# Will this change to a Trainium2 kernel pass its check?

The kernel runs 3 model parts in a row (vitl, musicgen, llama1b) on the 8 cores of one Trainium2 chip. It is written with Tile and Bass and kept as a source tree under src/, which a build step joins into one file. The check builds it, runs it in the instruction-level simulator with the race detector on, and compares the outputs with a reference. The source before the change passes.

## The change

~~~diff
--- a/src/common/consts.py
+++ b/src/common/consts.py
@@ -4,6 +4,7 @@
     def __init__(self, k):
         place = lambda name, shape, dtype=BF16: k.arena.place("const", name, shape, dtype)
         self.ident = place("ident", [128, 128])
+        self.eye24 = self.ident[0:OWN, 0:OWN]
         self.mask = place("mask", [TILE, TILE])
         self.sel = place("sel", [TILE, 2, OWN])
         self.sel12 = place("sel12", [TILE, 12])
--- a/src/common/owner.py
+++ b/src/common/owner.py
@@ -3,12 +3,17 @@
 from src.common.warm import OWN as OWN_WARM
 from src.common.warm import warm
 LR = (LEFT, RIGHT)
-def sum_rows(k, s, w, residual):
-    nc = k.nc
-    banks = [k.banks.of(w.h, 0, i)[0:OWN, :] for i in (0, 1)]
-    for bank, cols in zip(banks, LR):
-        for i, (lhsT, rows) in enumerate(residual):
-            nc.tensor.matmul(bank, lhsT=lhsT, rhs=rows[:, cols], start=i == 0, stop=False)
+def row_banks(k, w):
+    return [k.banks.of(w.h, 0, i)[0:OWN, :] for i in (0, 1)]
+def open_sums(k, name, w, residual):
+    with k.section(name) as s:
+        for bank, cols in zip(row_banks(k, w), LR):
+            for i, (lhsT, rows) in enumerate(residual):
+                ins = k.nc.tensor.matmul(bank, lhsT=lhsT, rhs=rows[:, cols], start=i == 0, stop=False)
+        s.pe(ins)
+        s.until(s.pe, k.banks.of(w.h, 0, 0), k.banks.of(w.h, 0, 1), *k.tensors_of(*(x for pair in residual for x in pair)))
+def sum_rows(k, s, w):
+    nc, banks = k.nc, row_banks(k, w)
     if OWN_WARM[w.h]:
         warm(k, s, k.banks.of(w.h, 1, 0), OWN_WARM[w.h])
         s.until(s.pe, k.banks.of(w.h, 1, 0))
@@ -25,37 +30,47 @@
         a = s.act(nc.scalar.activation(out=top[:, LR[i]], in_=banks[i], func=F.Copy))
     s.ends(s.act, top)
     return a
+def low_part(k, s, w, out, banks):
+    for bank, cols in zip(banks, LR):
+        s.dve(k.nc.vector.tensor_tensor(out=w.low[:, cols], in0=bank, in1=out[:, cols], op=A.subtract))
+    s.until(s.dve, w.low, out)
+    return s.dve.n
 def own_norm(k, s, w, out, banks, eps, low):
     nc, m = k.nc, w.moments
+    act, dve, pool = s.act, s.dve, s.pool
     nc.vector.wait_ge(s.pe.sem, s.pe.n)
-    stat = s.dve(nc.vector.bn_stats(out=m.raw[0:OWN, 0, :], in_=banks[0]))
-    pe, act, dve = s.pe, s.act, s.dve
-    top = top_part(k, s, out, banks, lambda i: (pe.sem, pe.n) if i else (dve.sem, stat))
+    stat = dve(nc.vector.bn_stats(out=m.raw[0:OWN, 0, :], in_=banks[0]))
+    pe = s.pe.sem, s.pe.n
+    top = top_part(k, s, out, banks, lambda i: pe if i else (dve.sem, stat))
     nc.vector.wait_ge(act.sem, top - 1)
-    s.dve(nc.vector.bn_stats(out=m.raw[0:OWN, 1, :], in_=banks[1]))
+    dve(nc.vector.bn_stats(out=m.raw[0:OWN, 1, :], in_=banks[1]))
     r, b = scales(k, s, m, OWN, eps)
+    norm = dict(func=F.Identity, bias=m.rs[0:OWN, 1:2], scale=m.rs[0:OWN, 0:1])
     if w.h:
-        nc.scalar.wait_ge(s.pool.sem, b)
-        s.act(nc.scalar.activation(out=w.yn[:, LEFT], in_=banks[0], func=F.Identity, bias=m.rs[0:OWN, 1:2], scale=m.rs[0:OWN, 0:1]))
-    else:
-        nc.vector.wait_ge(s.pool.sem, r)
-        nc.vector.wait_ge(act.sem, top)
-        s.dve(nc.vector.tensor_scalar(out=w.yn[:, LEFT], in0=banks[0], scalar1=m.mv[0:OWN, 0:1], scalar2=m.rs[0:OWN, 0:1], op0=A.subtract, op1=A.mult))
-        s.ends(s.dve, w.yn)
-        nc.scalar.wait_ge(s.pool.sem, b)
-    a = s.act(nc.scalar.activation(out=w.yn[:, RIGHT], in_=banks[1], func=F.Identity, bias=m.rs[0:OWN, 1:2], scale=m.rs[0:OWN, 0:1]))
-    s.ends(s.act, w.yn)
+        if low:
+            nc.vector.wait_ge(act.sem, top)
+            nc.scalar.wait_ge(dve.sem, low_part(k, s, w, out, banks))
+        nc.scalar.wait_ge(pool.sem, b)
+        for bank, cols in zip(banks, LR):
+            act(nc.scalar.activation(out=w.yn[:, cols], in_=bank, **norm))
+        s.ends(act, w.yn)
+        return
+    nc.vector.wait_ge(pool.sem, r)
+    nc.vector.wait_ge(act.sem, top)
+    dve(nc.vector.tensor_scalar(out=w.yn[:, LEFT], in0=banks[0], scalar1=m.mv[0:OWN, 0:1], scalar2=m.rs[0:OWN, 0:1], op0=A.subtract, op1=A.mult))
+    s.ends(dve, w.yn)
+    nc.scalar.wait_ge(pool.sem, b)
+    a = act(nc.scalar.activation(out=w.yn[:, RIGHT], in_=banks[1], **norm))
+    s.ends(act, w.yn)
     if low:
         nc.vector.wait_ge(act.sem, a)
-        s.dve(nc.vector.tensor_tensor(out=w.low[:, LEFT], in0=banks[0], in1=out[:, LEFT], op=A.subtract))
-        s.dve(nc.vector.tensor_tensor(out=w.low[:, RIGHT], in0=banks[1], in1=out[:, RIGHT], op=A.subtract))
-def own(k, name, w, residual, eps=None, low=False, out=None):
-    out = w.top if out is None else out
+        low_part(k, s, w, out, banks)
+def own(k, name, w, out, eps=None, low=False):
     with k.section(name) as s:
-        banks = sum_rows(k, s, w, residual)
+        banks = sum_rows(k, s, w)
         if eps is None:
-            pe, n = s.pe, s.pe.n
-            top_part(k, s, out, banks, lambda i: (pe.sem, n))
+            pe = s.pe.sem, s.pe.n
+            top_part(k, s, out, banks, lambda i: pe)
         else:
             own_norm(k, s, w, out, banks, eps, low)
             s.until(s.dve, *w.moments.all())
@@ -64,6 +79,4 @@
         for count in (s.act, s.dve):
             s.until(count, k.banks.of(w.h, 0, 0), k.banks.of(w.h, 0, 1))
         s.until(s.pe, *w.recv, k.consts.sel)
-        s.until(s.dve, *([w.low, out] if low else []))
-        s.until(s.pe, *k.tensors_of(*(x for pair in residual for x in pair), but=[out, w.low] if low else [out]))
 
--- a/src/common/warm.py
+++ b/src/common/warm.py
@@ -1,4 +1,4 @@
-OWN, MIX, FLIP = (0, 6), (0, 0), (8, 0)
+OWN, MIX, FLIP = (0, 0), (0, 0), (4, 0)
 def warm(k, s, bank, n):
     zero = k.consts.zero
     if n:
--- a/src/llama1b/gate.py
+++ b/src/llama1b/gate.py
@@ -3,14 +3,17 @@
 from src.llama1b.config import ROWS
 def gate(k, p):
     nc = k.nc
-    r = p.scale[:, 2:3]
     with k.section("llama_gate") as s:
         for i in range(16):
             for w, b in ((p.gate, 2), (p.up, 0)):
                 for h, cols in enumerate((LEFT, RIGHT)):
                     ins = nc.tensor.matmul(k.banks[b + h][0:ROWS, :], lhsT=p.hT[:, i, :], rhs=w[i // 4][:, i % 4, cols], start=i == 0, stop=i == 15)
-        n = s.pe(ins)
-        nc.scalar.wait_ge(s.pe.sem, n)
+        s.pe(ins)
+        s.until(s.pe, p.hT, *p.gate, *p.up, *k.banks.t[0:4])
+def hidden(k, p):
+    nc = k.nc
+    r = p.scale[:, 2:3]
+    with k.section("llama_hidden") as s:
         for h, cols in enumerate((LEFT, RIGHT)):
             a = s.act(nc.scalar.activation(out=p.act[:, cols], in_=k.banks[2 + h][0:ROWS, :], func=F.Silu, bias=0.0, scale=r))
             nc.vector.wait_ge(s.act.sem, a)
@@ -23,7 +26,7 @@
             n = s.pe(ins)
             nc.vector.wait_ge(s.pe.sem, n)
             s.dve(nc.vector.tensor_copy(out=p.hidT[:, 4 * h : 4 * h + 4, :].rearrange("p m t -> p (m t)"), in_=b[:, 0 : 4 * ROWS]))
-        s.until(s.pe, p.hT, p.hid, *p.gate, *p.up, k.consts.ident)
+        s.until(s.pe, p.hid, k.consts.ident)
         s.until(s.act, p.scale)
         s.until(s.dve, p.act, p.hidT, p.scale, *k.banks.t[0:4])
 
--- a/src/musicgen/own.py
+++ b/src/musicgen/own.py
@@ -1,12 +1,14 @@
-from src.common.owner import own
+from src.common.owner import open_sums, own
 from src.musicgen.config import EPS
-def after_attention(k, p, h, before):
-    w = k.half[h]
-    own(k, f"mg_own{h}", w, [(k.consts.ident[0:24, 0:24], before)], EPS, low=True)
+def open_input(k, p, h, rows):
+    open_sums(k, f"mg_open{h}", k.half[h], [(k.consts.eye24, rows)])
+def open_rows(k, name, h):
+    w, eye = k.half[h], k.consts.eye24
+    open_sums(k, f"mg_open_{name}{h}", w, [(eye, w.top), (eye, w.low)])
+def after_attention(k, p, h):
+    own(k, f"mg_own{h}", k.half[h], k.half[h].top, EPS, low=True)
 def after_cross(k, p, h):
-    w, eye = k.half[h], k.consts.ident[0:24, 0:24]
-    own(k, f"mg_own_cross{h}", w, [(eye, w.top), (eye, w.low)], EPS, low=True)
+    own(k, f"mg_own_cross{h}", k.half[h], k.half[h].top, EPS, low=True)
 def result(k, p, h):
-    w, eye = k.half[h], k.consts.ident[0:24, 0:24]
-    own(k, f"mg_out{h}", w, [(eye, w.top), (eye, w.low)])
+    own(k, f"mg_out{h}", k.half[h], k.half[h].top)
 
--- a/src/schedule.py
+++ b/src/schedule.py
@@ -41,92 +41,109 @@
     first, second = k.half
     x, llama = k.x, l.loads()
     enter(k, v, m, l, llama)
-    for w in k.half:
-        vitl_attn.rows(k, v, w.h)
-        vitl_attn.mix(k, v, w.h)
-        x.scatter_half(w)
+    vitl_attn.rows(k, v, 0)
+    vitl_attn.mix(k, v, 0)
+    x.scatter_half(first)
+    vitl_attn.rows(k, v, 1)
+    vitl_own.open_attention(k, v, 0)
     fold.products(k, "vitl_fold", [vitl_mlp.products(v)], 3)
+    mg_prepare.source(k, m)
     v.vec.widen()
     m.vec.widen()
     fold.biases(k, "vitl_fold_out", [vitl_mlp.products(v)], 3)
+    vitl_own.after_attention(k, v, 0)
+    x.normed(first)
     vitl_mlp.prepare(k, v)
-    for w in k.half:
-        vitl_own.after_attention(k, v, w.h)
-        x.normed(w)
+    fold.products(k, "mg_fold", mg_prepare.products(m), 3)
+    fold.biases(k, "mg_fold_out", mg_prepare.products(m), 3)
+    vitl_attn.mix(k, v, 1)
+    x.scatter_half(second)
     consts.preload(k, F.Sigmoid)
-    fold.products(k, "mg_fold", mg_prepare.products(m), 7)
-    k.stream.pump(m.loads()[9:], "mg_load_mlp", behind=[second.norm])
+    vitl_own.open_attention(k, v, 1)
+    k.stream.pump(m.loads()[9:10], "mg_load_up", behind=second.recv)
     vitl_mlp.up(k, v, 0)
+    vitl_own.after_attention(k, v, 1)
+    x.normed(second)
     vitl_mlp.down(k, v, 0)
     x.scatter_half(first)
-    fold.biases(k, "mg_fold_out", mg_prepare.products(m), 7)
     mg_prepare.scale(k, m, "wq", "g_a")
+    vitl_own.open_result(k, v, 0)
+    vitl_own.result(k, v, 0)
+    x.normed(first)
     vitl_mlp.up(k, v, 1)
     mg_prepare.scale(k, m, "wk", "g_a")
     vitl_mlp.down(k, v, 1)
     x.scatter_half(second)
     mg_prepare.scale(k, m, "wv", "g_a")
-    for w in k.half:
-        vitl_own.result(k, v, w.h)
-        x.normed(w)
     consts.preload(k, F.Exp)
-    mg_prepare.source(k, m)
+    k.stream.pump(m.loads()[10:] + llama[0:1], "mg_load_down", behind=second.recv)
+    mg_attn.heads(k, m, 0)
+    vitl_own.open_result(k, v, 1)
+    mg_attn.rows(k, m, 0)
+    vitl_own.result(k, v, 1)
+    x.normed(second)
+    mg_attn.mix(k, m, 0)
+    x.scatter_half(first)
     for w in k.half:
         x.result(w, v.y[w.h], w.rows, 6)
-    k.stream.pump(llama[0:2], "llama_load0", behind=[second.norm])
-    mg_attn.heads(k, m, 0)
-    mg_attn.rows(k, m, 0)
+    mg_own.open_input(k, m, 0, v.y[0])
     mg_attn.heads(k, m, 1)
-    mg_attn.mix(k, m, 0)
-    x.scatter_half(first)
+    mg_own.after_attention(k, m, 0)
+    x.normed(first)
     mg_attn.rows(k, m, 1)
     fold.products(k, "mg_fold_m", mg_prepare.later_products(m), 3)
     fold.biases(k, "mg_fold_m_out", mg_prepare.later_products(m), 3)
     mg_prepare.scale(k, m, "cq", "g_c")
     mg_attn.mix(k, m, 1)
     x.scatter_half(second)
-    for w in k.half:
-        mg_own.after_attention(k, m, w.h, v.y[w.h])
-        x.normed(w)
-    k.stream.pump(llama[2:4], "llama_load2", behind=[second.norm])
+    k.stream.pump(llama[1:3], "llama_load1", behind=second.recv)
     mg_cross.query(k, m, 0)
+    mg_own.open_input(k, m, 1, v.y[1])
     mg_cross.rows(k, m, 0)
-    mg_cross.query(k, m, 1)
+    mg_own.after_attention(k, m, 1)
+    x.normed(second)
     mg_cross.mix(k, m, 0)
     x.scatter_half(first)
+    mg_own.open_rows(k, "cross", 0)
+    mg_prepare.scale(k, m, "up", "g_m")
+    store(k, outs[0], 0, first.rows)
+    mg_own.after_cross(k, m, 0)
+    x.normed(first)
+    mg_cross.query(k, m, 1)
     mg_cross.rows(k, m, 1)
-    mg_prepare.scale(k, m, "up", "g_m")
+    store(k, outs[0], 1, second.rows)
     mg_cross.mix(k, m, 1)
     x.scatter_half(second)
-    store(k, outs[0], 0, first.rows)
-    store(k, outs[0], 1, second.rows)
-    for w in k.half:
-        mg_own.after_cross(k, m, w.h)
-        x.normed(w)
     consts.preload(k, F.Gelu_apprx_tanh)
-    k.stream.pump(llama[4:6], "llama_load4", behind=[second.norm])
+    mg_own.open_rows(k, "cross", 1)
+    k.stream.pump(llama[3:5], "llama_load3", behind=second.recv)
     mg_mlp.up(k, m, 0)
+    mg_own.after_cross(k, m, 1)
+    x.normed(second)
     mg_mlp.down(k, m, 0)
     x.scatter_half(first)
-    mg_mlp.up(k, m, 1)
     l.vec.widen()
+    mg_own.open_rows(k, "out", 0)
     mg_own.result(k, m, 0)
     x.result(first, first.top, first.rows1, 4)
+    mg_mlp.up(k, m, 1)
     mg_mlp.down(k, m, 1)
     x.scatter_half(second)
+    mg_own.open_rows(k, "out", 1)
     consts.preload(k, F.Silu)
     llama_rows.pick(k, l)
-    k.stream.pump(llama[6:12], "llama_load6", behind=[first.rows1])
+    k.stream.pump(llama[5:12], "llama_load5", behind=[first.rows1])
     llama_rows.flip(k, l)
     store(k, outs[1], 0, first.rows1)
     llama_rows.scale(k, l)
     llama_gate.gate(k, l)
     mg_own.result(k, m, 1)
     x.result(second, second.top, second.rows1, 4)
-    store(k, outs[1], 1, second.rows1)
+    llama_gate.hidden(k, l)
     for q in (0, 1):
         llama_down.down(k, l, q)
         x.scatter(q, l.send[q], l.recv[q])
+    store(k, outs[1], 1, second.rows1)
     for q in (0, 1):
         llama_down.own(k, l, q)
         x.gather(6 + q, l.y[q][:], l.all[:, q, :])
--- a/src/vitl/own.py
+++ b/src/vitl/own.py
@@ -1,10 +1,13 @@
-from src.common.owner import own
+from src.common.owner import open_sums, own
 from src.musicgen.config import EPS as NEXT_EPS
 from src.vitl.config import EPS
+def open_attention(k, p, h):
+    open_sums(k, f"vitl_open{h}", k.half[h], [(k.consts.eye24, p.xown[h]), (k.consts.ones[:], p.bo)])
 def after_attention(k, p, h):
-    eye, ones = k.consts.ident[0:24, 0:24], k.consts.ones[:]
-    own(k, f"vitl_own{h}", k.half[h], [(eye, p.xown[h]), (ones, p.bo)], EPS, low=True)
+    own(k, f"vitl_own{h}", k.half[h], k.half[h].top, EPS, low=True)
+def open_result(k, p, h):
+    w, eye = k.half[h], k.consts.eye24
+    open_sums(k, f"vitl_open_out{h}", w, [(eye, w.top), (eye, w.low), (k.consts.ones[:], p.bdown)])
 def result(k, p, h):
-    w, eye = k.half[h], k.consts.ident[0:24, 0:24]
-    own(k, f"vitl_out{h}", w, [(eye, w.top), (eye, w.low), (k.consts.ones[:], p.bdown)], NEXT_EPS, out=p.y[h])
+    own(k, f"vitl_out{h}", k.half[h], p.y[h], NEXT_EPS)
 
~~~

## Review

The change splits the owner sums of src/common/owner.py into an opening section and a closing section and reorders src/schedule.py. The first question is which files src/ holds and how they are named.

~~~text
$ wc -l src/*
    1 src/NAME
    1 src/__init__.py
  206 src/build.py
    1 src/common/__init__.py
   50 src/common/arena.py
   12 src/common/banks.py
   52 src/common/consts.py
   46 src/common/core.py
   30 src/common/exchange.py
   26 src/common/flip.py
   32 src/common/fold.py
   51 src/common/mix.py
   11 src/common/mlp.py
   20 src/common/norm.py
   15 src/common/ops.py
   68 src/common/owner.py
   16 src/common/project.py
   40 src/common/softmax.py
   33 src/common/stream.py
   51 src/common/vectors.py
    7 src/common/warm.py
   22 src/common/work.py
    1 src/llama1b/__init__.py
    3 src/llama1b/config.py
   37 src/llama1b/down.py
   28 src/llama1b/gate.py
   31 src/llama1b/plan.py
   36 src/llama1b/rows.py
   16 src/main.py
    1 src/musicgen/__init__.py
   26 src/musicgen/attn.py
    2 src/musicgen/config.py
   23 src/musicgen/cross.py
   19 src/musicgen/mlp.py
   11 src/musicgen/own.py
   28 src/musicgen/plan.py
   25 src/musicgen/prepare.py
  152 src/schedule.py
    1 src/vitl/__init__.py
   12 src/vitl/attn.py
    2 src/vitl/config.py
   65 src/vitl/enter.py
   34 src/vitl/mlp.py
    9 src/vitl/own.py
   32 src/vitl/plan.py
 1385 total
~~~

The listing named 45 entries with 1385 lines in total, with src/schedule.py at 152 lines. The next question is what the unchanged schedule holds, in particular the order of sections and the pumps of the load stream.

~~~text
$ cat -n src/schedule.py | sed -n '1,80p'
1	import concourse.bass as bass
2	from concourse import mybir
3	from src.common import consts, fold
4	from src.common.core import Core
5	from src.common.exchange import Exchange
6	from src.common.ops import BF16, F
7	from src.common.stream import Stream
8	from src.common.work import Half
9	from src.llama1b import down as llama_down
10	from src.llama1b import gate as llama_gate
11	from src.llama1b import rows as llama_rows
12	from src.llama1b.plan import Plan as LlamaPlan
13	from src.musicgen import attn as mg_attn
14	from src.musicgen import cross as mg_cross
15	from src.musicgen import mlp as mg_mlp
16	from src.musicgen import own as mg_own
17	from src.musicgen import prepare as mg_prepare
18	from src.musicgen.plan import Plan as MgPlan
19	from src.vitl import attn as vitl_attn
20	from src.vitl import enter as vitl_enter
21	from src.vitl import mlp as vitl_mlp
22	from src.vitl import own as vitl_own
23	from src.vitl.plan import Plan as VitlPlan
24	E = mybir.EngineType
25	def store(k, out, h, rows):
26	    for t in (0, 1):
27	        at = 96 * (2 * h + t)
28	        k.nc.sync.dma_start(out=out[at : at + 96, :], in_=rows[:, t, :])
29	def run(tc, ins, outs):
30	    k = Core(tc, ins, outs)
31	    k.ds = bass.ds
32	    k.stream = Stream(k)
33	    k.half = [Half(k, h) for h in (0, 1)]
34	    k.flipT = [k.arena.place("flipT", f"flipT{t}", [128, 768], BF16) for t in (0, 1)]
35	    v, m, l = VitlPlan(k), MgPlan(k), LlamaPlan(k)
36	    k.x = Exchange(k, [t for w in k.half for t in (*w.recv, w.norm, w.rows, w.rows1)])
37	    with tc.manual_schedule(engines={E.Activation, E.DVE, E.Pool, E.SP}):
38	        stages(k, v, m, l, outs)
39	    k.x.close()
40	def stages(k, v, m, l, outs):
41	    first, second = k.half
42	    x, llama = k.x, l.loads()
43	    enter(k, v, m, l, llama)
44	    for w in k.half:
45	        vitl_attn.rows(k, v, w.h)
46	        vitl_attn.mix(k, v, w.h)
47	        x.scatter_half(w)
48	    fold.products(k, "vitl_fold", [vitl_mlp.products(v)], 3)
49	    v.vec.widen()
50	    m.vec.widen()
51	    fold.biases(k, "vitl_fold_out", [vitl_mlp.products(v)], 3)
52	    vitl_mlp.prepare(k, v)
53	    for w in k.half:
54	        vitl_own.after_attention(k, v, w.h)
55	        x.normed(w)
56	    consts.preload(k, F.Sigmoid)
57	    fold.products(k, "mg_fold", mg_prepare.products(m), 7)
58	    k.stream.pump(m.loads()[9:], "mg_load_mlp", behind=[second.norm])
59	    vitl_mlp.up(k, v, 0)
60	    vitl_mlp.down(k, v, 0)
61	    x.scatter_half(first)
62	    fold.biases(k, "mg_fold_out", mg_prepare.products(m), 7)
63	    mg_prepare.scale(k, m, "wq", "g_a")
64	    vitl_mlp.up(k, v, 1)
65	    mg_prepare.scale(k, m, "wk", "g_a")
66	    vitl_mlp.down(k, v, 1)
67	    x.scatter_half(second)
68	    mg_prepare.scale(k, m, "wv", "g_a")
69	    for w in k.half:
70	        vitl_own.result(k, v, w.h)
71	        x.normed(w)
72	    consts.preload(k, F.Exp)
73	    mg_prepare.source(k, m)
74	    for w in k.half:
75	        x.result(w, v.y[w.h], w.rows, 6)
76	    k.stream.pump(llama[0:2], "llama_load0", behind=[second.norm])
77	    mg_attn.heads(k, m, 0)
78	    mg_attn.rows(k, m, 0)
79	    mg_attn.heads(k, m, 1)
80	    mg_attn.mix(k, m, 0)
~~~

Owner sums use banks.of with a half and an index. The question is which PSUM banks banks.of returns for each half, since an open sum now stays live across other sections.

~~~text
$ cat -n src/common/banks.py | sed -n '1,12p'
1	from src.common.ops import BF16, F32
2	class Banks:
3	    def __init__(self, nc):
4	        self.t = [nc.alloc_psum_tensor(f"bank{i}", [128, 512], F32) for i in range(8)]
5	    def of(self, half, tile, i):
6	        return self.t[4 * half + 2 * tile + i]
7	    def half(self, half):
8	        return self.t[4 * half : 4 * half + 4]
9	    def __getitem__(self, i):
10	        return self.t[i]
11	def b16(bank):
12	    return bank[:].bitcast(BF16)
~~~

Banks.of gives banks 0 and 1 for half 0 and banks 4 and 5 for half 1 as owner banks. Hazards named: (a) banks left open between open_sums and own, (b) p.bo read before v.vec.widen, (c) moved source and fold memory, (d) recv held by pumps. The question here is where bo, xown and y lie.

~~~text
$ cat -n src/vitl/plan.py | sed -n '1,32p'
1	from src.common.norm import Moments
2	from src.common.ops import BF16, F32, OWN
3	from src.common.vectors import Columns, Vectors, over_channels
4	class Plan:
5	    def __init__(self, k):
6	        a, ins = k.arena, k.ins
7	        i = self.ins = {n.removeprefix("vitl_"): ins[n] for n in ins if n.startswith("vitl_")}
8	        self.wq, self.wk, self.wv = (a.place(f"vitl_{n}", f"vitl_{n}", [128, 8, 128], BF16) for n in ("wq", "wk", "wv"))
9	        self.wo = a.place("vitl_wo", "vitl_wo", [128, 1024], BF16)
10	        self.up = a.place("vitl_up", "vitl_up", [128, 8, 512], BF16)
11	        self.down = a.place("vitl_down", "vitl_down", [128, 4, 1024], BF16)
12	        entry = lambda name, shape, dtype=BF16: a.place("vitl_entry", name, shape, dtype)
13	        self.x = [entry(f"x{c}", [128, 1024]) for c in range(3)]
14	        self.n = [entry(f"xn{c}", [128, 1024]) for c in range(3)]
15	        self.hT = entry("xT", [128, 8, 384])
16	        self.xown = [entry(f"xown{h}", [OWN, 1024]) for h in (0, 1)]
17	        self.y = [a.place("vitl_entry", f"vitl_y{h}", [OWN, 1024], BF16, at=2048 * h) for h in (0, 1)]
18	        self.bo, self.bdown = entry("vitl_bo", [1, 1024]), entry("vitl_bdown", [1, 1024])
19	        self.gate = [a.place("flipT", f"vitl_gate{t}", [128, 192], F32, at=1536 * t) for t in (0, 1)]
20	        self.moments = [Moments(k, "vitl_entry", f"mx{c}") for c in range(3)]
21	        c = over_channels
22	        self.first = Vectors(k, "vitl", [("g_a", c(i["g_a"][:])), ("b_a", c(i["b_a"][:]))])
23	        self.vec = Vectors(k, "vitl_m", [("g_m", c(i["g_m"][:])), ("b_m", c(i["b_m"][:]))])
24	        self.cols = Columns(k, "vitl", [(n, i[b][:].unsqueeze(0)) for n, b in (("bq", "b_q"), ("bk", "b_k"), ("bv", "b_v"), ("bup", "b_up"))])
25	        self.bup = a.place("const", "vitl_up_bias", [128, 4], F32)
26	        self.bgate = a.place("const", "vitl_gate_bias", [128, 4], F32)
27	    def loads(self):
28	        i = self.ins
29	        t = lambda n: i[n][:, :].rearrange("(p j) e -> p j e", j=8)
30	        return [(self.wk, t("w_k")), (self.wq, t("w_q")), (self.wv, t("w_v")), (self.wo, i["w_o"][:, :]), (self.up, t("w_up")),
31	                (self.bo, i["b_o"][:].unsqueeze(0)), (self.down, i["w_down"][:, :].rearrange("(m p) e -> p m e", p=128)),
32	                (self.bdown, i["b_down"][:].unsqueeze(0))]
~~~

The question is how Vectors.load and Vectors.widen write the bias rows, for hazard (b).

~~~text
$ cat -n src/common/vectors.py | sed -n '1,51p'
1	from src.common.ops import BF16, F32
2	class Vectors:
3	    def __init__(self, k, layer, spec):
4	        self.k, self.layer, self.spec = k, layer, spec
5	        width = sum(src.shape[1] for _, src in spec)
6	        self.raw = k.arena.place("const", f"{layer}_raw", [128, width], BF16)
7	        self.wide = k.arena.place("const", f"{layer}_wide", [128, width], F32)
8	        self.at, n = {}, 0
9	        for name, src in spec:
10	            self.at[name] = slice(n, n + src.shape[1])
11	            n += src.shape[1]
12	    def load(self, engine):
13	        for name, src in self.spec:
14	            engine.dma_start(out=self.raw[:, self.at[name]], in_=src, allow_slow_non_contiguous=True)
15	    def widen(self):
16	        with self.k.section(f"{self.layer}_widen") as s:
17	            s.dve(self.k.nc.vector.tensor_copy(out=self.wide[:], in_=self.raw[:]))
18	            s.until(s.dve, self.raw, self.wide)
19	    def __getitem__(self, name):
20	        return self.wide[:, self.at[name]]
21	    def bf16(self, name):
22	        return self.raw[:, self.at[name]]
23	def over_channels(src):
24	    return src.rearrange("(p j) -> p j", j=8)
25	class Columns:
26	    def __init__(self, k, layer, spec):
27	        self.k, self.layer, self.spec = k, layer, spec
28	        width = sum(src.shape[1] for _, src in spec)
29	        self.row = k.arena.place("vitl_entry", f"{layer}_row", [1, width], BF16)
30	        self.wide = k.arena.place("const", f"{layer}_columns", [128, width // 128], F32)
31	        self.at, n = {}, 0
32	        for name, src in spec:
33	            self.at[name] = slice(n, n + src.shape[1])
34	            n += src.shape[1]
35	    def load(self, engine):
36	        for name, src in self.spec:
37	            engine.dma_start(out=self.row[:, self.at[name]], in_=src)
38	    def spread(self, bank):
39	        k, nc = self.k, self.k.nc
40	        n = self.wide.shape[1]
41	        with k.section(f"{self.layer}_columns") as s:
42	            for i in range(n):
43	                ins = nc.tensor.matmul(k.banks[bank][:, i : i + 1], lhsT=self.row[:, 128 * i : 128 * i + 128], rhs=k.consts.ones[:, 0:1], start=True, stop=True)
44	            p = s.pe(ins)
45	            nc.vector.wait_ge(s.pe.sem, p)
46	            s.dve(nc.vector.tensor_copy(out=self.wide[:], in_=k.banks[bank][:, 0:n]))
47	            s.until(s.pe, self.row, k.consts.ones)
48	            s.until(s.dve, self.wide, k.banks[bank])
49	    def __getitem__(self, name):
50	        at = self.at[name]
51	        return self.wide[:, at.start // 128 : at.stop // 128]
~~~

For hazards (a) and (c), fold.products (vitl_fold) and fold.biases (vitl_fold_out) run with number 3 while sums are open in banks 0 and 1. The question is which banks and tiles fold writes.

~~~text
$ cat -n src/common/fold.py | sed -n '1,32p'
1	from src.common.ops import A, group
2	def products(k, name, parts, bank):
3	    bank = k.banks[bank]
4	    with k.section(name) as s:
5	        col = 0
6	        for weights, vec, bias, out, more in parts:
7	            for w in weights:
8	                for m in range(w.shape[2] // 128):
9	                    group(k, s, bank[:, col : col + 1], [(w[:, j, 128 * m : 128 * m + 128], vec.bf16(bias)[:, j : j + 1]) for j in range(8)])
10	                    col += 1
11	            s.until(s.pe, *weights, vec.raw)
12	        s.until(s.pe, bank)
13	def biases(k, name, parts, bank):
14	    nc, bank, col = k.nc, k.banks[bank], 0
15	    with k.section(name) as s:
16	        for weights, vec, bias, out, more in parts:
17	            src = bank[:, col : col + out.shape[1]]
18	            col += out.shape[1]
19	            if more is None:
20	                s.dve(nc.vector.tensor_copy(out=out[:], in_=src))
21	            else:
22	                s.dve(nc.vector.tensor_tensor(out=out[:], in0=src, in1=more, op=A.add))
23	                s.until(s.dve, *k.tensors_of(more))
24	            s.ends(s.dve, out)
25	        s.until(s.dve, bank)
26	def scale(k, name, weights, vec, gain):
27	    with k.section(name) as s:
28	        for w in weights:
29	            for j in range(8):
30	                s.dve(k.nc.vector.tensor_scalar(out=w[:, j, :], in0=w[:, j, :], scalar1=vec[gain][:, j : j + 1], scalar2=None, op0=A.mult))
31	            s.ends(s.dve, w)
32	        s.until(s.dve, vec.wide)
~~~

For hazard (c), mg_prepare.source moves from after the vitl results to before both widens, in a stretch with open banks 0 and 1. The question is what source, scale and products read and write.

~~~text
$ cat -n src/musicgen/prepare.py | sed -n '1,25p'
1	from src.common.banks import b16
2	from src.common import fold
3	from src.common.ops import F, group
4	def source(k, p):
5	    nc, bank = k.nc, k.banks[3]
6	    with k.section("mg_source") as s:
7	        b = b16(bank)
8	        for j in range(6):
9	            n = s.pe(nc.tensor.transpose(b[:, 128 * j : 128 * j + 128], p.mem[:, j::6], k.consts.ident[:]))
10	        nc.scalar.wait_ge(s.pe.sem, n)
11	        n = s.act(nc.scalar.activation(out=p.memT[:].rearrange("p j t -> p (j t)"), in_=b[:, 0:768], func=F.Copy))
12	        nc.tensor.wait_ge(s.act.sem, n)
13	        group(k, s, bank[:, 0:128], [(p.ck[:, j, :], p.memT[:, j, :]) for j in range(6)])
14	        n = group(k, s, bank[:, 128:256], [(p.memT[:, j, :], p.cv[:, j, :]) for j in range(6)])
15	        nc.vector.wait_ge(s.pe.sem, n)
16	        s.dve(nc.vector.tensor_copy(out=p.kT[:], in_=bank[:, 0:128]))
17	        s.dve(nc.vector.tensor_copy(out=p.v[:], in_=bank[:, 128:256]))
18	        s.dve(nc.vector.memset(p.zero[:], 0.0))
19	        s.rest(p.mem, p.memT, p.ck, p.cv, p.kT, p.v, p.zero, k.consts.ident, bank)
20	def products(p):
21	    return [([p.wq, p.wk, p.wv], p.vec, "b_a", p.bias, None), ([p.cq], p.vec, "b_c", p.cbias, None)]
22	def later_products(p):
23	    return [([p.up], p.vec, "b_m", p.ubias, None)]
24	def scale(k, p, name, gain):
25	    fold.scale(k, f"mg_scale_{name}", [getattr(p, name)], p.vec, gain)
~~~

The ViT-L plan showed bo loaded as a plain row outside the widened vectors, which answers (b), and source writes bank 3, the same number that fold uses. For (a), mlp.up of half 0 runs while half 1 sums are open, and prepare runs between the first own and the others. The question is which banks ViT-L's mlp code uses.

~~~text
$ cat -n src/vitl/mlp.py | sed -n '1,34p'
1	from src.common.flip import flip_half, flipped
2	from src.common import fold
3	from src.common.mlp import down_half, up_half
4	from src.common.ops import A, F
5	from src.vitl.config import GATE
6	def products(p):
7	    return [p.up], p.vec, "b_m", p.bup, p.cols["bup"]
8	def prepare(k, p):
9	    with k.section("vitl_gate_bias") as s:
10	        s.dve(k.nc.vector.tensor_scalar(out=p.bgate[:], in0=p.bup[:], scalar1=GATE, scalar2=None, op0=A.mult))
11	        s.until(s.dve, p.bup, p.bgate)
12	    fold.scale(k, "vitl_scale", [p.up], p.vec, "g_m")
13	def up(k, p, h):
14	    w, nc, freed = k.half[h], k.nc, {}
15	    with k.section(f"vitl_up{h}") as s:
16	        flip_half(k, s, w)
17	        flipped(k, s, w)
18	        def act(s, w, m, bank):
19	            gate = p.gate[m % 2]
20	            nc.scalar.wait_ge(s.pe.sem, s.pe.n)
21	            if m >= 2:
22	                nc.scalar.wait_ge(s.dve.sem, freed[m - 2])
23	            n = s.act(nc.scalar.activation(out=gate[:], in_=bank, func=F.Sigmoid, bias=p.bgate[:, m : m + 1], scale=GATE))
24	            nc.vector.wait_ge(s.act.sem, n)
25	            freed[m] = s.dve(nc.vector.scalar_tensor_tensor(out=w.hidT[:, m, :], in0=bank, scalar=p.bup[:, m : m + 1], in1=gate[:], op0=A.add, op1=A.mult))
26	        up_half(k, s, w, p.up, act)
27	        s.ends(s.dve, w.hidT)
28	        s.until(s.pe, p.up)
29	        s.until(s.act, p.bgate)
30	        s.until(s.dve, p.bup, *p.gate, *k.banks.half(h))
31	def down(k, p, h):
32	    w = k.half[h]
33	    with k.section(f"vitl_down{h}") as s:
34	        down_half(k, s, w, p.down)
~~~

For (a), ViT-L mlp.up ends on the banks of its own half. Lines 16 and 17 of ViT-L mlp.py call flip_half and flipped for the half. The question for (a) is which banks src/common/flip.py uses with its warm matmuls, now 4 in number for half 0.

~~~text
$ cat -n src/common/flip.py | sed -n '1,26p'
1	from src.common.banks import b16
2	from src.common.ops import F, TILE, tile
3	from src.common.warm import FLIP, warm
4	def flip_half(k, s, w):
5	    nc = k.nc
6	    warm(k, s, k.banks.of(w.h, 0, 0), FLIP[w.h])
7	    for t in (0, 1):
8	        bank = b16(k.banks.of(w.h, t, 0))
9	        for j in range(8):
10	            ins = nc.tensor.transpose(bank[:, TILE * j : TILE * j + TILE], w.norm[:, t, j::8], k.consts.ident[0:TILE, 0:TILE])
11	        n = s.pe(ins)
12	        src = bank[:, 0 : 8 * TILE].rearrange("p (j i) -> p j i", i=TILE)
13	        if t == 0:
14	            nc.vector.wait_ge(s.pe.sem, n)
15	            s.dve(nc.vector.tensor_copy(out=w.hT[:, :, tile(t)], in_=src))
16	        else:
17	            nc.scalar.wait_ge(s.pe.sem, n)
18	            s.act(nc.scalar.activation(out=w.hT[:, :, tile(t)], in_=src, func=F.Copy))
19	    s.until(s.pe, w.norm, k.consts.ident)
20	    s.ends(s.dve, w.hT, k.banks.of(w.h, 0, 0))
21	    s.ends(s.act, w.hT, k.banks.of(w.h, 1, 0))
22	def flipped(k, s, w):
23	    if s.act.n:
24	        k.nc.tensor.wait_ge(s.dve.sem, s.dve.n)
25	        k.nc.tensor.wait_ge(s.act.sem, s.act.n)
26	    s.until(s.pe, w.hT)
~~~

For (a), MusicGen heads of half 1 and rows of half 0 run between opening and closing sums of the other half. The question is which banks src/common/mix.py takes.

~~~text
$ cat -n src/common/mix.py | sed -n '1,51p'
1	from src.common.banks import b16
2	from src.common.ops import A, F, LEFT, RIGHT, TILE, tile
3	from src.common.warm import MIX, warm
4	def mix_half(k, s, w, values, wo, bias):
5	    nc, b = k.nc, w
6	    flipped, mixed = {}, {}
7	    for t in (0, 1):
8	        flipped[t] = flip_rows(k, s, w, t, values(t))
9	    warm(k, s, k.banks.of(w.h, 0, 1), MIX[w.h])
10	    for t in (0, 1):
11	        nc.tensor.wait_ge(*flipped[t])
12	        bank, vs = k.banks.of(w.h, t, 1), values(t)
13	        for head in (0, 1):
14	            r = slice(64 * head, 64 * head + 64)
15	            for i, (v, n) in enumerate(vs):
16	                col = (head * len(vs) + i) * TILE
17	                ins = nc.tensor.matmul(bank[r, 0:TILE], lhsT=v[0:n, r], rhs=k.flipT[t][0:n, col : col + TILE], start=i == 0, stop=i == len(vs) - 1)
18	        m = s.pe(ins)
19	        nc.vector.wait_ge(s.pe.sem, m)
20	        mixed[t] = s.dve(nc.vector.tensor_scalar(out=w.mixT[:, tile(t)], in0=bank[:, 0:TILE], scalar1=bias, scalar2=None, op0=A.add))
21	    for t in (0, 1):
22	        nc.tensor.wait_ge(s.dve.sem, mixed[t])
23	        send_tile(k, s, w, t, [(w.mixT[:, tile(t)], wo[:])])
24	    s.until(s.pe, *b.probs, *k.flipT, w.mixT, wo, k.consts.ident)
25	    s.until(s.dve, *k.tensors_of(bias))
26	def flip_rows(k, s, w, t, vs):
27	    nc, b = k.nc, w
28	    bank, n = b16(k.banks.of(w.h, t, 0)), vs[0][1]
29	    for head in (0, 1):
30	        for i in range(len(vs)):
31	            col = (head * len(vs) + i) * TILE
32	            ins = nc.tensor.transpose(bank[0:n, col : col + TILE], b.probs[t][:, head, n * i : n * i + n], k.consts.ident[0:TILE, 0:TILE])
33	    p, cols = s.pe(ins), 2 * len(vs) * TILE
34	    if t == 0:
35	        nc.scalar.wait_ge(s.pe.sem, p)
36	        return s.act.sem, s.act(nc.scalar.activation(out=k.flipT[t][0:n, 0:cols], in_=bank[0:n, 0:cols], func=F.Copy))
37	    nc.vector.wait_ge(s.pe.sem, p)
38	    return s.dve.sem, s.dve(nc.vector.tensor_copy(out=k.flipT[t][0:n, 0:cols], in_=bank[0:n, 0:cols]))
39	def send_tile(k, s, w, t, pairs):
40	    nc = k.nc
41	    left, right = k.banks.of(w.h, t, 0), k.banks.of(w.h, t, 1)
42	    for bank, cols in ((left, LEFT), (right, RIGHT)):
43	        for i, (lhsT, rhs) in enumerate(pairs):
44	            ins = nc.tensor.matmul(bank[0:TILE, :], lhsT=lhsT, rhs=rhs[:, cols], start=i == 0, stop=i == len(pairs) - 1)
45	        n = s.pe(ins)
46	    nc.scalar.wait_ge(s.pe.sem, n - 1)
47	    s.act(nc.scalar.activation(out=w.send[t][:, LEFT], in_=left[0:TILE, :], func=F.Copy))
48	    nc.vector.wait_ge(s.pe.sem, n)
49	    s.dve(nc.vector.tensor_copy(out=w.send[t][:, RIGHT], in_=right[0:TILE, :]))
50	    s.ends(s.act, w.send[t], left)
51	    s.ends(s.dve, w.send[t], right)
~~~

source writes bank 3, columns 0 to 255 among them, between vitl_fold and vitl_fold_out, an overwrite of weight for (c). Both fold.products and source write through a group helper imported from src/common/ops.py. The question for (c) is whether group starts each accumulation afresh, so that source overwrites rather than adds, and what OWN is.

~~~text
$ cat -n src/common/ops.py | sed -n '1,15p'
1	from concourse import mybir
2	BF16, F32 = mybir.dt.bfloat16, mybir.dt.float32
3	A = mybir.AluOpType
4	F = mybir.ActivationFunctionType
5	X = mybir.AxisListType.X
6	TILE = 96
7	HALF = 2 * TILE
8	OWN = 2 * 12
9	LEFT, RIGHT = slice(0, 512), slice(512, 1024)
10	def tile(t):
11	    return slice(TILE * t, TILE * t + TILE)
12	def group(k, s, out, pairs):
13	    for i, (lhsT, rhs) in enumerate(pairs):
14	        ins = k.nc.tensor.matmul(out, lhsT=lhsT, rhs=rhs, start=i == 0, stop=i == len(pairs) - 1)
15	    return s.pe(ins)
~~~

group uses start at i 0, so source overwrites bank 3. The question for (a) is which banks softmax rows use.

~~~text
$ cat -n src/common/softmax.py | sed -n '1,40p'
1	from src.common.ops import A, F, TILE, X, tile
2	def scores(k, s, w, t, keys, causal):
3	    nc = k.nc
4	    for head in (0, 1):
5	        bank, r, at = k.banks.of(w.h, t, head), slice(64 * head, 64 * head + 64), 0
6	        for kT, n in keys:
7	            last = at + n == sum(n for _, n in keys)
8	            ins = nc.tensor.matmul(bank[0:TILE, at : at + n], lhsT=w.qT[r, tile(t)], rhs=kT[r, 0:n], start=at == 0, stop=last and not causal)
9	            at += n
10	        if causal:
11	            ins = nc.tensor.matmul(bank[0:TILE, at - TILE : at], lhsT=k.consts.ident[0:TILE, 0:TILE], rhs=k.consts.mask[:], start=False, stop=True)
12	        s.pe(ins)
13	    return at
14	def softmax_half(k, s, w, keys, causal=False):
15	    nc, b = k.nc, w
16	    width, peak, exp = {}, {}, {}
17	    for t in (0, 1):
18	        width[t] = scores(k, s, w, t, keys(t), causal)
19	        scored = s.pe.n
20	        for head in (0, 1):
21	            nc.vector.wait_ge(s.pe.sem, scored - 1 + head)
22	            peak[t, head] = s.dve(nc.vector.tensor_reduce(out=b.peak[t][:, head : head + 1], in_=k.banks.of(w.h, t, head)[0:TILE, 0 : width[t]],
23	                                                          axis=X, op=A.max, negate=True))
24	    for t in (0, 1):
25	        for head in (0, 1):
26	            nc.scalar.wait_ge(s.dve.sem, peak[t, head])
27	            exp[t] = s.act(nc.scalar.activation(out=b.probs[t][:, head, 0 : width[t]], in_=k.banks.of(w.h, t, head)[0:TILE, 0 : width[t]], func=F.Exp,
28	                                                bias=b.peak[t][:, head : head + 1], scale=1.0, accum_out=b.total[t][:, head : head + 1]))
29	    for t in (0, 1):
30	        nc.vector.wait_ge(s.act.sem, exp[t])
31	        r = s.dve(nc.vector.reciprocal(out=b.inv[t][:], in_=b.total[t][:]))
32	        nc.vector.wait_ge(s.dve.sem, r)
33	        for head in (0, 1):
34	            p = b.probs[t][:, head, 0 : width[t]]
35	            s.dve(nc.vector.tensor_scalar(out=p, in0=p, scalar1=b.inv[t][:, head : head + 1], scalar2=None, op0=A.mult))
36	        s.ends(s.dve, b.probs[t], b.total[t], b.inv[t])
37	    s.until(s.act, *b.peak, *k.banks.half(w.h))
38	    s.until(s.pe, w.qT)
39	    if causal:
40	        s.until(s.pe, k.consts.ident, k.consts.mask)
~~~

The softmax lines take banks.of(w.h, t, head), the banks of their own half. The forecast rests on bank 3 between src/schedule.py's vitl_fold and vitl_fold_out. Does the check of the changed kernel end with outputs that differ from the reference?

## Verdict

1. The change splits owner sums into open and close sections and reorders src/schedule.py. It also puts mg_prepare.source between vitl_fold and vitl_fold_out.
2. Before, those folds (schedule.py 48 and 51) had two widens between them, which touch no bank (vectors.py 15-18). source ran at line 73.
3. fold.products with 3 leaves the ViT-L up products in bank 3, columns 0 to 3 (bup has 4 columns, vitl/plan.py 25). source uses the same bank 3 (prepare.py 5): transposes, then group into columns 0:128 and 128:256, each with start at i == 0 (ops.py 14).
4. source is written between the two folds, so biases likely reads what source left in those columns. p.bup becomes MusicGen keys plus cols["bup"]; prepare turns it into bgate, and vitl up uses both. This fires without a race: the values are finite and wrong, likely beyond tolerance.
5. Open sums: flip, mix and softmax use banks of their own half; source and the folds use bank 3, outside owner banks 0, 1, 4 and 5. Closed on these lines; project.py, common/mlp.py, llama1b/rows.py and cross rows were not read in full.
6. bo is a loaded row, not a widened vector (vitl/plan.py 18, 31). Closed.
7. Pumps held by second.recv stay open. They weigh less.

Forecast: wrong values.

## The check

~~~text
tile_stack_vitl_musicgen_llama1b.py: 38 modules, 1252 lines
Relative error of output 0 in the simulator: 6.654e-01
Relative error of output 1 in the simulator: 8.438e-01
Relative error of output 2 in the simulator: 8.451e-01
E   AssertionError: relative error 6.653699e-01 > 2e-2 in output 0
E   assert 0.6653698718989873 < 0.02
1 failed
~~~

## Finding the cause

The check failed with relative errors 6.654e-01, 8.438e-01 and 8.451e-01 in outputs 0, 1 and 2 against a limit of 2e-2, and no race or deadlock was printed. The question is the exact order of the fold lines and mg_prepare.source in the changed schedule.

~~~text
$ cat -n src/schedule.py | sed -n '40,76p'
40	def stages(k, v, m, l, outs):
41	    first, second = k.half
42	    x, llama = k.x, l.loads()
43	    enter(k, v, m, l, llama)
44	    vitl_attn.rows(k, v, 0)
45	    vitl_attn.mix(k, v, 0)
46	    x.scatter_half(first)
47	    vitl_attn.rows(k, v, 1)
48	    vitl_own.open_attention(k, v, 0)
49	    fold.products(k, "vitl_fold", [vitl_mlp.products(v)], 3)
50	    mg_prepare.source(k, m)
51	    v.vec.widen()
52	    m.vec.widen()
53	    fold.biases(k, "vitl_fold_out", [vitl_mlp.products(v)], 3)
54	    vitl_own.after_attention(k, v, 0)
55	    x.normed(first)
56	    vitl_mlp.prepare(k, v)
57	    fold.products(k, "mg_fold", mg_prepare.products(m), 3)
58	    fold.biases(k, "mg_fold_out", mg_prepare.products(m), 3)
59	    vitl_attn.mix(k, v, 1)
60	    x.scatter_half(second)
61	    consts.preload(k, F.Sigmoid)
62	    vitl_own.open_attention(k, v, 1)
63	    k.stream.pump(m.loads()[9:10], "mg_load_up", behind=second.recv)
64	    vitl_mlp.up(k, v, 0)
65	    vitl_own.after_attention(k, v, 1)
66	    x.normed(second)
67	    vitl_mlp.down(k, v, 0)
68	    x.scatter_half(first)
69	    mg_prepare.scale(k, m, "wq", "g_a")
70	    vitl_own.open_result(k, v, 0)
71	    vitl_own.result(k, v, 0)
72	    x.normed(first)
73	    vitl_mlp.up(k, v, 1)
74	    mg_prepare.scale(k, m, "wk", "g_a")
75	    vitl_mlp.down(k, v, 1)
76	    x.scatter_half(second)
~~~

The read showed mg_prepare.source at line 50, between products at 49 and biases at 53, all on bank 3. The question is whether project.py, left unread so far, takes banks of another half while sums are open.

~~~text
$ grep -rnE bank src/common/project.py
3:    nc, bank = k.nc, k.banks.of(w.h, 0, 1)
4:    n = group(k, s, bank[:, 0:192], [(wq[:, j, :], hT(j)) for j in range(8)])
6:        n = group(k, s, bank[:, 192:384], [(wk[:, j, :], hT(j)) for j in range(8)])
8:    s.dve(nc.vector.tensor_scalar(out=w.qT[:], in0=bank[:, 0:192], scalar1=bq, scalar2=0.125, op0=A.add, op1=A.mult))
10:        s.dve(nc.vector.tensor_scalar(out=w.kT[:], in0=bank[:, 192:384], scalar1=bk, scalar2=None, op0=A.add))
12:    nc, bank = k.nc, k.banks.of(w.h, 1, 1)
14:        n = group(k, s, bank[0:TILE, 128 * t : 128 * t + 128], [(hT(j)[:, tile(t)], wv[:, j, :]) for j in range(8)])
16:    s.act(nc.scalar.activation(out=w.v[:].rearrange("p t e -> p (t e)"), in_=bank[0:TILE, 0:256], func=F.Copy))
~~~

The project.py lines take banks.of with their own half; common/mlp.py is another helper left unread. The question is which banks up_half and down_half take for their half.

~~~text
$ grep -rnE 'bank|send_tile|for ' src/common/mlp.py
1:from src.common.mix import send_tile
4:    for m in range(4):
5:        bank = k.banks.of(w.h, m // 2, m % 2)[:, 0:192]
6:        group(k, s, bank, [(weight[:, j, 128 * m : 128 * m + 128], w.hT[:, j, :]) for j in range(8)])
7:        act(s, w, m, bank)
9:    for t in (0, 1):
10:        send_tile(k, s, w, t, [(w.hidT[:, m, tile(t)], weight[:, m, :]) for m in range(4)])
~~~

MusicGen's cross rows of half 0 run while the sums of half 1 are open. The question is which banks, tiles and helpers src/musicgen/cross.py names.

~~~text
$ grep -rnE . src/musicgen/cross.py
1:from src.common.flip import flip_half, flipped
2:from src.common.mix import mix_half
3:from src.common.project import q_and_k
4:from src.common.softmax import softmax_half
5:from src.musicgen.config import SOURCE
6:def query(k, p, h):
7:    w = k.half[h]
8:    with k.section(f"mg_query{h}") as s:
9:        flip_half(k, s, w)
10:        flipped(k, s, w)
11:        q_and_k(k, s, w, lambda j: w.hT[:, j, :], p.cq, None, p.cbias[:], None)
12:        s.until(s.pe, p.cq)
13:        s.until(s.dve, w.qT, p.cbias, k.banks.of(h, 0, 1))
14:def rows(k, p, h):
15:    w = k.half[h]
16:    with k.section(f"mg_cross_rows{h}") as s:
17:        softmax_half(k, s, w, lambda t: [(p.kT, SOURCE)])
18:        s.until(s.pe, p.kT)
19:def mix(k, p, h):
20:    w = k.half[h]
21:    with k.section(f"mg_cross_mix{h}") as s:
22:        mix_half(k, s, w, lambda t: [(p.v, SOURCE)], p.co, p.zero[:])
23:        s.until(s.pe, p.v)
~~~

The project.py, mlp.py and softmax lines take banks of their own half, so the sections read between an open sum and its close leave that sum's banks alone. Does the check pass once mg_prepare.source stands behind the ViT-L biases fold?

The check names relative error 6.654e-01 in output 0 against 2e-2, and no race, so finite values are wrong. In src/schedule.py, line 49 (fold.products, vitl_fold) leaves the folded ViT-L up bias in columns 0 to 3 of bank 3, and line 53 (fold.biases, vitl_fold_out) reads it there. The change put mg_prepare.source at line 50 between them. source also takes bank 3 (src/musicgen/prepare.py line 5): its transposes and its matmuls into columns 0 to 255 overwrite those four columns. So p.bup receives MusicGen keys plus the up bias, bgate is made from p.bup in prepare, and ViT-L up uses both. Outputs 1 and 2 inherit the error from the layers that follow.

~~~diff
--- a/src/schedule.py
+++ b/src/schedule.py
@@ -47,10 +47,10 @@
     vitl_attn.rows(k, v, 1)
     vitl_own.open_attention(k, v, 0)
     fold.products(k, "vitl_fold", [vitl_mlp.products(v)], 3)
-    mg_prepare.source(k, m)
     v.vec.widen()
     m.vec.widen()
     fold.biases(k, "vitl_fold_out", [vitl_mlp.products(v)], 3)
+    mg_prepare.source(k, m)
     vitl_own.after_attention(k, v, 0)
     x.normed(first)
     vitl_mlp.prepare(k, v)
~~~

The kernel should build and pass: vitl_fold_out reads the sums of vitl_fold before source overwrites bank 3, and source still stands ahead of the first ViT-L owner close. The errors of the three outputs likely fall below 2e-2.

~~~text
tile_stack_vitl_musicgen_llama1b.py: 38 modules, 1252 lines
Relative error of output 0 in the simulator: 3.859e-03
Relative error of output 1 in the simulator: 5.946e-03
Relative error of output 2 in the simulator: 6.979e-03
1 passed
~~~

The fix was run again with one part left out at a time (lines of the changed kernel):
- src/schedule.py:50: needed; without it: E   AssertionError: relative error 6.653699e-01 > 2e-2 in output 0
- src/schedule.py:54: needed; without it: E   concourse.bass_interp.WorkerFailure: Worker process crashed during simulation: 1 (exit code 1), 2 (exit code 1), 3 (exit code 1), 4 (exit code 1), 5 (exit code 1), 6 (exit code 1), 7 (exit code 1)

## Why

In the changed src/schedule.py, fold.products (vitl_fold) leaves the folded ViT-L up bias in columns 0 to 3 of bank 3, and fold.biases (vitl_fold_out) adds cols["bup"] to it and stores the sum in p.bup. The change put mg_prepare.source between the two; source also takes bank 3 (src/musicgen/prepare.py, line 5) and overwrites those columns. Output 0 was off by 6.654e-01 against 2e-2; with only source moved behind fold.biases, the check passed with 3.859e-03. The runs do not separate source's transposes from its matmul groups.

In these runs, the order with source writing bank 3 between vitl_fold and vitl_fold_out failed, while in the source before the change and in the version that passed no section written between a fold's products and its biases writes that fold's bank.

Read before the verdict: src/schedule.py:1-80, src/common/banks.py:1-12, src/vitl/plan.py:1-32, src/common/vectors.py:1-51, src/common/fold.py:1-32, src/musicgen/prepare.py:1-25, src/vitl/mlp.py:1-34, src/common/flip.py:1-26, src/common/mix.py:1-51, src/common/ops.py:1-15, src/common/softmax.py:1-40.
